# Will this change to a Trainium2 kernel pass its check?

The kernel runs 3 model parts in a row (olmo, olmoed, whisper) on the 8 cores of one Trainium2 chip. It is written with Tile and Bass and kept as a source tree under src/, which a build step joins into one file. The check builds it, runs it in the instruction-level simulator with the race detector on, and compares the outputs with a reference. The source before the change passes.

## The change

~~~diff
--- a/src/common/heads.py
+++ b/src/common/heads.py
@@ -29,8 +29,8 @@
         return y
     def run(self, x, w, names, r=None, before=None):
         self.names = names
-        yield from self.project(x, w, r, before)
-        yield from self.norm_factors(x, w["v"])
+        yield from self.project(x, w, before)
+        yield from self.norm_factors(x, w["v"], r)
         yield from self.weigh()
         heads = []
         for g in range(self.n):
--- a/src/common/layout.py
+++ b/src/common/layout.py
@@ -27,7 +27,7 @@
     ],
 ]
 SMALL = [
-    [("ss_all", 512), ("rows_0", 512), ("rows_1", 512), ("ss", 32), ("factors", 32), ("scales", 32), ("top", 32), ("r", 32), ("factor", 32)],
+    [("ss_all", 512), ("rows_0", 512), ("rows_1", 512), ("ss", 32), ("factors", 32), ("scales", 32), ("top", 32), ("r", 32), ("factor", 32), ("share", 32)],
     [("rows_0", 512), ("top", 32), ("merge_top", 96), ("merge_sum", 96), ("merge_w", 160), ("merge_s", 160), ("merge_r", 96)],
 ]
 GLU = [("clamped", 1024), ("sig", 1024), ("pre", 1024), ("hid", 512), ("hidT_0", 512), ("hidT_1", 512)]
--- a/src/common/queries.py
+++ b/src/common/queries.py
@@ -1,7 +1,6 @@
 from dataclasses import dataclass
 from src.common.consts import ACT, ALU, CORES, F32, P
 from src.common.exchange import ON_ROWS
-from src.common.norms import inverse_root
 from src.common.rope import rotate
 @dataclass
 class HeadsConfig:
@@ -25,18 +24,17 @@
         for j, b in enumerate(blocks):
             self.nc.tensor.transpose(bank[:, j, :], b, self.lane.consts.ident[:])
         return bank
-    def project(self, x, w, r, before):
+    def project(self, x, w, before):
         nc, lane = self.nc, self.lane
         self.ss, self.rot = lane.sb("ss", [P, 2 * self.n], F32), []
         for g in range(self.n):
             yield from before and before(g) or ()
             qk = self.bank(f"qk{g}", [P, 512])
             project(nc, x[g], w["qk"], qk)
-            self.r = r and (yield from r)
             junk = lane.sb("rope_b", [P, 256])
             for i in range(2):
                 out = self.ss[:, 2 * g + i : 2 * g + i + 1]
-                nc.scalar.activation(junk[:], qk[:, 256 * i : 256 * (i + 1)], ACT.Square, scale=1.0 if r is None else self.r, accum_out=out)
+                nc.scalar.activation(junk[:], qk[:, 256 * i : 256 * (i + 1)], ACT.Square, accum_out=out)
             self.rot.append(rotate(lane, qk[:], *self.tables[g](), g))
             yield 4200, 0
     def project_values(self, x, w):
@@ -44,7 +42,7 @@
             v = self.bank(f"v{g}", [P, 256])
             project(self.nc, x[g], w, v)
             self.nc.scalar.activation(self.values[g][:], v[:], ACT.Copy, scale=1.0 if self.r is None else self.r)
-    def norm_factors(self, x, wv):
+    def norm_factors(self, x, wv, r):
         nc, lane, n, c = self.nc, self.lane, self.n, self.lane.consts
         rows = self.bank("row", [2 * n, P])
         nc.tensor.matmul(rows[:], self.ss[:], c.ident32[:], start=True, stop=True)
@@ -53,6 +51,7 @@
         phase, ss = lane.phase, self.names[0]
         phase.gather(ss, mine[:], ON_ROWS)
         lane.close(ss)
+        self.r = r and (yield from r)
         self.project_values(x, wv)
         qT = self.turn("qT", [self.rot[g][:, h, :] for g in range(n) for h in range(2)])
         self.qT = lane.sb("qT", [P, 2 * n, P])
@@ -61,7 +60,12 @@
         total = self.bank("row", [P, 2 * n])
         nc.tensor.matmul(total[:], phase[ss][:], c.pick[2 * n][:], start=True, stop=True)
         f, self.scales = lane.sb("factors", [P, 2 * n], F32), lane.sb("scales", [P, 2, n], F32)
-        inverse_root(lane, f[:], total[:], 2048, self.cfg.eps)
+        share = 1.0 / 2048
+        if self.r is not None:
+            share = lane.sb("share", [P, 1], F32)
+            nc.vector.scalar_tensor_tensor(share[:], self.r, 1.0 / 2048, self.r, op0=ALU.mult, op1=ALU.mult)
+        nc.scalar.activation(f[:], total[:], ACT.Ln, scale=share if self.r is None else share[:], bias=c.eps(self.cfg.eps))
+        nc.scalar.activation(f[:], f[:], ACT.Exp, scale=-0.5)
         if self.r is not None:
             nc.vector.tensor_scalar(f[:], f[:], self.r, None, op0=ALU.mult)
         for g in range(n):
--- a/src/olmoed/stages.py
+++ b/src/olmoed/stages.py
@@ -8,7 +8,10 @@
 def scaled_input(arena, x, gain):
     h = arena.sb("hT_2", [P, 16, P])
     for k in range(16):
-        arena.nc.scalar.mul(h[:, k, :], x[:, k, :], gain[:, k : k + 1])
+        if k % 2:
+            arena.nc.scalar.mul(h[:, k, :], x[:, k, :], gain[:, k : k + 1])
+        else:
+            arena.nc.vector.tensor_scalar(h[:, k, :], x[:, k, :], gain[:, k : k + 1], None, op0=ALU.mult)
     return h
 def input_factor(lane, x):
     nc, c = lane.nc, lane.consts
--- a/src/whisper/block.py
+++ b/src/whisper/block.py
@@ -52,7 +52,7 @@
     def attend(self):
         lane, nc, v = self.lane, self.nc, self.vec
         h = layer_norm(lane, self.x, self.sums, v("g_a"), v("b_a"))
-        yield 300, 2400
+        yield 300, 0
         heads = yield from self_attention(lane, h, self.wt, {"q": v("b_q"), "k": v("b_k")}, self.bias_v, self.q_self, (0, 1, 2, 3, 7))
         y = yield from project_heads(lane, heads, self.wt["o"])
         for k in ("q", "k", "v"):
--- a/src/whisper/selfattn.py
+++ b/src/whisper/selfattn.py
@@ -16,7 +16,7 @@
     for j in range(c.KT):
         nc.tensor.matmul(values[:], x(j), w["v"][j], start=j == 0, stop=j == c.KT - 1)
     nc.vector.tensor_tensor(v[:], values[:], bias_v[:T], op=ALU.add)
-    yield 5000, 500
+    yield 5000, 0
     s = arena.bank(banks[3], [T, c.HEADS, T])
     for j in range(c.HEADS):
         rows = P if j < 4 else 64
@@ -24,10 +24,10 @@
         nc.tensor.matmul(s[:, j, :], q[:rows, j, :], kT[:rows, j // 2, :], start=False, stop=True)
     top, shifted, e = lane.sb("top", [T, c.HEADS], F32), lane0(arena, "shifted", [T, c.HEADS, T], F32), lane0(arena, "weights", [T, c.HEADS, T])
     shifted_exponentials(nc, e[:], shifted[:], s[:], top[:], c.SCALE)
-    yield 700, 1800
+    yield 700, 0
     eT = lane0(arena, "weightsT", [T, c.HEADS, T])
     flip(arena, banks[4], [e[:, j, :] for j in range(c.HEADS)], eT[:], nc.scalar.copy)
-    yield 300, 500
+    yield 300, 0
     sums, mix = arena.bank(banks[0], [P, c.HEADS, T]), arena.bank(banks[1], [P, c.HEADS, T])
     nc.tensor.matmul(sums[:].rearrange("p h t -> p (h t)"), k.ones[:T, :], eT[:].rearrange("p h t -> p (h t)"), start=True, stop=True)
     for j in range(c.HEADS):
~~~

## Review

The diff moves the input-norm factor later in src/common/queries.py, splits a scaling loop over two engines in src/olmoed/stages.py, and changes yields in src/whisper. The first question is what project, norm_factors and the phase code in queries.py look like before the change.

~~~text
$ cat -n src/common/queries.py | sed -n '1,80p'
1	from dataclasses import dataclass
2	from src.common.consts import ACT, ALU, CORES, F32, P
3	from src.common.exchange import ON_ROWS
4	from src.common.norms import inverse_root
5	from src.common.rope import rotate
6	@dataclass
7	class HeadsConfig:
8	    eps: float
9	    scale: float
10	    gap: int
11	    gap_mix: int
12	    banks: dict
13	def project(nc, hT, w, bank):
14	    for k in range(16):
15	        nc.tensor.matmul(bank[:], hT[:, k, :], w[k], start=k == 0, stop=k == 15)
16	    w.done()
17	class Projected:
18	    def __init__(self, lane, cfg, tables, kT, values):
19	        self.lane, self.cfg, self.tables, self.kT, self.values = lane, cfg, tables, kT, values
20	        self.nc, self.n = lane.nc, len(tables)
21	    def bank(self, name, shape, dtype=F32):
22	        return self.lane.arena.bank(self.cfg.banks[name], shape, dtype)
23	    def turn(self, name, blocks):
24	        bank = self.lane.arena.bank(self.cfg.banks[name], [P, len(blocks), P], blocks[0].dtype)
25	        for j, b in enumerate(blocks):
26	            self.nc.tensor.transpose(bank[:, j, :], b, self.lane.consts.ident[:])
27	        return bank
28	    def project(self, x, w, r, before):
29	        nc, lane = self.nc, self.lane
30	        self.ss, self.rot = lane.sb("ss", [P, 2 * self.n], F32), []
31	        for g in range(self.n):
32	            yield from before and before(g) or ()
33	            qk = self.bank(f"qk{g}", [P, 512])
34	            project(nc, x[g], w["qk"], qk)
35	            self.r = r and (yield from r)
36	            junk = lane.sb("rope_b", [P, 256])
37	            for i in range(2):
38	                out = self.ss[:, 2 * g + i : 2 * g + i + 1]
39	                nc.scalar.activation(junk[:], qk[:, 256 * i : 256 * (i + 1)], ACT.Square, scale=1.0 if r is None else self.r, accum_out=out)
40	            self.rot.append(rotate(lane, qk[:], *self.tables[g](), g))
41	            yield 4200, 0
42	    def project_values(self, x, w):
43	        for g in range(self.n):
44	            v = self.bank(f"v{g}", [P, 256])
45	            project(self.nc, x[g], w, v)
46	            self.nc.scalar.activation(self.values[g][:], v[:], ACT.Copy, scale=1.0 if self.r is None else self.r)
47	    def norm_factors(self, x, wv):
48	        nc, lane, n, c = self.nc, self.lane, self.n, self.lane.consts
49	        rows = self.bank("row", [2 * n, P])
50	        nc.tensor.matmul(rows[:], self.ss[:], c.ident32[:], start=True, stop=True)
51	        mine = lane.sb("ss_rows", [2 * n, P], F32)
52	        nc.scalar.copy(mine[:], rows[:])
53	        phase, ss = lane.phase, self.names[0]
54	        phase.gather(ss, mine[:], ON_ROWS)
55	        lane.close(ss)
56	        self.project_values(x, wv)
57	        qT = self.turn("qT", [self.rot[g][:, h, :] for g in range(n) for h in range(2)])
58	        self.qT = lane.sb("qT", [P, 2 * n, P])
59	        nc.vector.tensor_copy(self.qT[:], qT[:])
60	        yield 500, self.cfg.gap
61	        total = self.bank("row", [P, 2 * n])
62	        nc.tensor.matmul(total[:], phase[ss][:], c.pick[2 * n][:], start=True, stop=True)
63	        f, self.scales = lane.sb("factors", [P, 2 * n], F32), lane.sb("scales", [P, 2, n], F32)
64	        inverse_root(lane, f[:], total[:], 2048, self.cfg.eps)
65	        if self.r is not None:
66	            nc.vector.tensor_scalar(f[:], f[:], self.r, None, op0=ALU.mult)
67	        for g in range(n):
68	            k = self.rot[g][:, 2:, :]
69	            nc.vector.tensor_scalar(k, k, f[:, 2 * g + 1 : 2 * g + 2], None, op0=ALU.mult)
70	        for i, s in enumerate((self.cfg.scale, -self.cfg.scale)):
71	            nc.gpsimd.tensor_scalar(self.scales[:, i, :], f[:, 0::2], s, None, op0=ALU.mult)
~~~

The question is who calls scaled_input and input_factor in src/olmoed/stages.py, and whether ALU is imported in that file, since the new branch uses ALU.mult.

~~~text
$ cat -n src/olmoed/stages.py | sed -n '1,80p'
1	import concourse.bass as bass
2	from src.common.consts import ACT, ALU, CORES, F32, P
3	from src.common.glu import glu
4	from src.common.heads import Heads, parts
5	from src.common.norms import inverse_root, own_part, send_own
6	from src.common.reduce import partials_part, send_partials, sum_received
7	from src.olmoed import config, plan
8	def scaled_input(arena, x, gain):
9	    h = arena.sb("hT_2", [P, 16, P])
10	    for k in range(16):
11	        arena.nc.scalar.mul(h[:, k, :], x[:, k, :], gain[:, k : k + 1])
12	    return h
13	def input_factor(lane, x):
14	    nc, c = lane.nc, lane.consts
15	    total = lane.bank("V", [1, P])
16	    for k in range(0, 16, 4):
17	        sq = lane.sb(("sq_a", "sq_b")[k // 4 % 2], [P, 4, P])
18	        nc.scalar.activation(sq[:], x[:, k : k + 4, :], ACT.Square)
19	        for i in range(4):
20	            nc.tensor.matmul(total[:], c.ones[:, :1], sq[:, i, :], start=k + i == 0, stop=k + i == 15)
21	    row = lane.sb("row_0", [1, P], F32)
22	    nc.scalar.copy(row[:], total[:])
23	    yield 1100, 600
24	    return token_factor(lane, row[:], c.ones32[:1, :1])[:]
25	def token_factor(lane, rows, ones):
26	    column = lane.bank("V", [P, 1])
27	    lane.nc.tensor.matmul(column[:], rows, ones, start=True, stop=True)
28	    r = lane.sb("r", [P, 1], F32)
29	    inverse_root(lane, r[:], column[:], 2048, config.EPS)
30	    return r
31	class Block:
32	    def __init__(self, arena, lane, stream, w, vec):
33	        self.arena, self.lane, self.vec = arena, lane, vec
34	        self.weights, self.blocks = plan.attention_weights(stream, w), []
35	    def ask_experts(self, stream, w, experts):
36	        self.blocks = [*self.blocks, *plan.expert_blocks(stream, w, experts)]
37	    def parts(self):
38	        lane = self.lane
39	        return dict(zip(("ss_2", "mix_2"), parts(lane, ("mix_all_2",)))) | {"h": own_part(lane, "h_all_2", 1)}
40	    def late_parts(self):
41	        return {"sum_2": partials_part(self.arena, "rs_in_2")}
42	    def attend(self, x, table, values, pid):
43	        arena, lane, nc, vec = self.arena, self.lane, self.lane.nc, self.vec
44	        h, kT = scaled_input(arena, x, vec["olmoed_g_a"]), arena.sb("kT_2", [P, 2, P])
45	        heads = Heads(lane, config.HEADS, [lambda: table], kT, values)
46	        (mix,) = yield from heads.run([h], self.weights, ("ss_2", "mix_2"), input_factor(lane, x))
47	        y = heads.out_project(0, mix, self.weights["o"])
48	        self.own = own = arena.sb("own", [P, 2, P], F32)
49	        nc.vector.tensor_tensor(own[:], x[:, bass.ds(pid * 2, 2), :], y[:], op=ALU.add)
50	        h = lane.sb("yg_0", [P, 2, P])
51	        for m in range(2):
52	            nc.vector.tensor_scalar(h[:, m, :], own[:, m, :], vec["olmoed_g_m"][:, m : m + 1], None, op0=ALU.mult)
53	        self.h, self.rows = send_own(lane, "h", h, own[:])
54	        yield 3500, config.GAP_SEND
55	    def experts(self, steps, gates):
56	        lane = self.lane
57	        r = token_factor(lane, self.rows[:], lane.consts.ones32[:CORES, :1])
58	        factor = lane.sb("factor", [P, config.EXPERTS], F32)
59	        lane.nc.vector.tensor_scalar(factor[:], gates[:], r[:], None, op0=ALU.mult)
60	        r = r, r[:]
61	        self.accs = []
62	        h = lane.phase["h"], self.h
63	        yield from glu(steps, h, self.blocks, self.accs, r, lambda u: (factor, factor[:, u // 2 : u // 2 + 1]), gap=config.GAP)
64	    def send(self):
65	        lane = self.lane
66	        self.received = send_partials(lane, "sum_2", self.accs, self.arena.sb("rs_out_2", [P, CORES, 256]))
67	        yield 0, 3500
68	    def settle(self):
69	        y = sum_received(self.lane, self.received)
70	        mine = self.arena.sb("own_out", [P, 2, P])
71	        self.lane.nc.vector.tensor_tensor(mine[:], self.own[:], y[:], op=ALU.add)
72	        return mine
~~~

The diff shows SMALL and GLU of the layout whole, but not the groups of LANES or the code that places them. The question is how src/common/layout.py turns these lists into offsets, and what follows the small region that gains 32 bytes.

~~~text
$ cat -n src/common/layout.py | sed -n '1,80p'
1	PAGE = 4096
2	SLOT_BYTES = 8192
3	SLOTS = 16
4	FIXED = [("ident", 256), ("mask", 256), ("ones", 256), ("ones32", 512), ("ident32", 512), ("scalars", 32), ("probe", 32), ("pick_2", 32), ("pick_4", 32)]
5	FIXED += [("vec_1", 128), ("vec_2", 352), ("mem_kT", 4608), ("mem_v", 3840), ("sums_x", 768)]
6	FIXED += [(f"{k}_{i}", 1024) for i in range(3) for k in ("cos_table", "sin_table")]
7	FIXED += [("kT_1", 1024), ("kT_2", 512)] + [(f"values_{i}", 512) for i in range(3)] + [("own", 1024), ("own_out", 512), ("gates", 32)]
8	ROT = [("rot_0", 1024), ("rot_1", 1024), ("qT", 1024)]
9	HEADS = [("pT_0", 512), ("pT_1", 1024), ("mixT_0", 512), ("mixT_1", 512)]
10	TILE = lambda g: [(f"{n}_{g}", 512) for n in ("yg", "sq", "row")]
11	NORM = [("log", 512), ("rbc", 256), ("part0", 1024), ("part1", 1024)]
12	LANES = [
13	    [
14	        ROT + [("rope_a", 1024), ("rope_b", 1024)],
15	        ROT + [("ss_rows", 512)],
16	        ROT + HEADS + [("probs_0", 512), ("probs_1", 1024)],
17	        ROT + HEADS + [("recip_0", 1024), ("recip_1", 1024)],
18	        TILE(0) + TILE(1) + NORM,
19	        [("sq_a", 1024), ("sq_b", 1024)],
20	        [("kT", 576), ("v", 640), ("shifted", 1920), ("weights", 960), ("weightsT", 960), ("inverse", 1920)],
21	        [("cross_0", 1536), ("cross_1", 1536), ("cross_2", 1536), ("crossT_0", 1152), ("crossT_1", 1152), ("partial", 704)],
22	    ],
23	    [
24	        TILE(0) + NORM + [("bias_cv", 640)],
25	        [("heads", 576), ("x", 384), ("squares", 768), ("sums", 768), ("share", 512), ("mean", 384), ("var", 384), ("inv", 384), ("hid_T", 960), ("high", 384), ("low", 384), ("nat", 512)],
26	        [("even", 2560), ("odd", 2560), ("mixed", 1920)],
27	    ],
28	]
29	SMALL = [
30	    [("ss_all", 512), ("rows_0", 512), ("rows_1", 512), ("ss", 32), ("factors", 32), ("scales", 32), ("top", 32), ("r", 32), ("factor", 32)],
31	    [("rows_0", 512), ("top", 32), ("merge_top", 96), ("merge_sum", 96), ("merge_w", 160), ("merge_s", 160), ("merge_r", 96)],
32	]
33	GLU = [("clamped", 1024), ("sig", 1024), ("pre", 1024), ("hid", 512), ("hidT_0", 512), ("hidT_1", 512)]
34	PAGES = [
35	    ["x_nat_0", "mix_all_0", "rs_in_0", "rs_out_2", "nat_2", "rs_out_3"],
36	    ["x_nat_1", "mix_all_1", "y2_all_0", "rs_in_2"],
37	    ["y_all_0", "mix_all_2", "nat_0"],
38	    ["y_all_1", "h_all_2"],
39	    ["rs_in_1", "nat_1"],
40	    ["y2_all_1"],
41	    ["xT_0"],
42	    ["xT_1"],
43	    ["rs_out_0", "hT_2", "rs_out_1", "x4T"],
44	]
45	OVER_PAGES = {
46	    1: [("mix_all_3", 4608), ("x_all_c", 3072), ("x_all_m", 3072), ("partials", 5440), ("sums_c", 768), ("sums_m", 768)],
47	    6: [("bias_v", 640), ("q_self", 960), ("q_cross", 960), ("own_3", 768), ("ln_t", 1920), ("ln_h", 1920), ("vec_rows_2", 256)],
48	    8: [("cos_raw", 384), ("sin_raw", 384), ("gain_rows", 2048), ("vec_rows_1", 256)],
49	}
50	def build_plan():
51	    plan = {}
52	    def put(entries, at, suffix=""):
53	        for name, size in entries:
54	            plan[name + suffix] = (at, size)
55	            at += -(-size // 32) * 32
56	        return at
57	    at = put(FIXED + GLU, 0)
58	    for lane, groups in enumerate(LANES):
59	        at = put(SMALL[lane], at, f".{lane}")
60	        at = max(put(group, at, f".{lane}") for group in groups)
61	    for i, names in enumerate(PAGES):
62	        end = put(OVER_PAGES.get(i, ()), at)
63	        assert end <= at + PAGE * (len(PAGES) - i)
64	        for name in names:
65	            put([(name, PAGE)] if isinstance(name, str) else [(name[0], 2 * PAGE)], at)
66	        at += PAGE
67	    return plan, at
~~~

In layout.py, lane 0 places sq_a and sq_b at the same start as rot_0 and rot_1 (lines 8, 14, 19). That is hazard one: input_factor now runs while rot_0 is live. Hazard two is bank V. The question is where sb and bank are defined.

~~~text
$ grep -rnE 'def (sb|bank|close|lane0|rotate|inverse_root|eps|gather)\b|build_plan|rot_0|rot_\{|input_factor|\.share|"share"' src
src/olmoed/stages.py:13:def input_factor(lane, x):
src/olmoed/stages.py:46:        (mix,) = yield from heads.run([h], self.weights, ("ss_2", "mix_2"), input_factor(lane, x))
src/whisper/selfattn.py:44:def lane0(arena, name, shape, dtype=None):
src/whisper/norm.py:23:    share = lane.sb("share", [c.OWNERS, P], F32)
src/whisper/memory.py:15:    def bank(self):
src/common/queries.py:21:    def bank(self, name, shape, dtype=F32):
src/common/arena.py:6:from src.common.layout import SLOT_BYTES, SLOTS, build_plan
src/common/arena.py:12:        self.plan, self.ring_at = build_plan()
src/common/arena.py:22:    def sb(self, name, shape, dtype=BF16):
src/common/arena.py:29:    def bank(self, n, shape, dtype=F32, banks=1):
src/common/arena.py:32:    def close(self):
src/common/lane.py:7:    def sb(self, name, shape, dtype=BF16):
src/common/lane.py:9:    def bank(self, which, shape, dtype=F32):
src/common/lane.py:14:    def close(self, name):
src/common/consts.py:33:    def eps(self, value, rows=P):
src/common/rope.py:12:def rotate(lane, x, cos, sin, tile):
src/common/rope.py:14:    a, b, out = (lane.sb(t, shape) for t in ("rope_a", "rope_b", f"rot_{tile}"))
src/common/layout.py:8:ROT = [("rot_0", 1024), ("rot_1", 1024), ("qT", 1024)]
src/common/layout.py:25:        [("heads", 576), ("x", 384), ("squares", 768), ("sums", 768), ("share", 512), ("mean", 384), ("var", 384), ("inv", 384), ("hid_T", 960), ("high", 384), ("low", 384), ("nat", 512)],
src/common/layout.py:50:def build_plan():
src/common/exchange.py:14:    def gather(self, name, mine, pattern, i=0):
src/common/exchange.py:18:    def close(self, name):
src/common/norms.py:3:def inverse_root(lane, out, total, count, eps):
~~~

The grep showed input_factor has one caller, stages.py line 46, and rotate allocates rot_{tile} (rope.py line 14). The question is how arena.sb assigns memory.

~~~text
$ cat -n src/common/arena.py | sed -n '1,80p'
1	from contextlib import ExitStack
2	from math import prod
3	import concourse.bass as bass
4	from src.common.consts import BF16, F32, P, Consts
5	from src.common.exchange import Line
6	from src.common.layout import SLOT_BYTES, SLOTS, build_plan
7	BANK_BYTES = 2048
8	SIZES = {BF16: 2, F32: 4}
9	class Arena:
10	    def __init__(self, tc):
11	        self.tc, self.nc = tc, tc.nc
12	        self.plan, self.ring_at = build_plan()
13	        self.stack = ExitStack()
14	        self.sbuf = self.stack.enter_context(tc.tile_pool(name="sbuf", bufs=1))
15	        self.psum = self.stack.enter_context(tc.tile_pool(name="psum", bufs=1, space=bass.MemoryType.PSUM))
16	        self.made, self.line = 0, Line(tc)
17	        self.consts = Consts(self)
18	    def _tile(self, pool, name, shape, dtype, offset):
19	        self.made += 1
20	        name = f"{name.replace('.', '_l')}_{self.made}"
21	        return pool.tile(shape, dtype, name=name, tag=name, offset=offset)
22	    def sb(self, name, shape, dtype=BF16):
23	        at, size = self.plan[name]
24	        assert prod(shape[1:]) * SIZES[dtype] <= size, (name, shape)
25	        return self._tile(self.sbuf, name, shape, dtype, at)
26	    def slot(self, i):
27	        assert i < SLOTS
28	        return self._tile(self.sbuf, f"slot{i}", [P, SLOT_BYTES // 2], BF16, self.ring_at + i * SLOT_BYTES)
29	    def bank(self, n, shape, dtype=F32, banks=1):
30	        assert prod(shape[1:]) * SIZES[dtype] <= banks * BANK_BYTES, shape
31	        return self._tile(self.psum, f"bank{n}", shape, dtype, n * BANK_BYTES)
32	    def close(self):
33	        self.stack.close()
~~~

arena.py line 25 places tiles at fixed offsets. The question is what the pages in docs say on overlapping tiles, last readers and cycles.

~~~text
$ grep -rnE 'overlap|deadlock|cycle|release' docs
(library or docs, not printed)
~~~

The banks given to Lane, which decide what V maps to, are still unseen. The question is where Lane is constructed, and with which banks.

~~~text
$ grep -rnE 'Lane\(|attend\(|Block\(|banks' src
src/olmoed/stages.py:42:    def attend(self, x, table, values, pid):
src/olmoed/config.py:4:HEADS = HeadsConfig(eps=EPS, scale=0.088388348, gap=7000, gap_mix=9500, banks=BANKS)
src/olmoed/plan.py:13:    return [lambda e=e, i=i: Block(*loads[e], WIDTH * i, 2 * i, i == 1) for e in experts for i in range(2)]
src/whisper/selfattn.py:7:def self_attention(lane, h, w, bias, bias_v, q, banks):
src/whisper/selfattn.py:10:    split_queries(nc, q, heads_T(lane, banks[0], w["q"], x, T), bias["q"])
src/whisper/selfattn.py:11:    keys = heads_T(lane, banks[1], w["k"], x, T)
src/whisper/selfattn.py:15:    values = arena.bank(banks[2], [T, c.COLS])
src/whisper/selfattn.py:20:    s = arena.bank(banks[3], [T, c.HEADS, T])
src/whisper/selfattn.py:29:    flip(arena, banks[4], [e[:, j, :] for j in range(c.HEADS)], eT[:], nc.scalar.copy)
src/whisper/selfattn.py:31:    sums, mix = arena.bank(banks[0], [P, c.HEADS, T]), arena.bank(banks[1], [P, c.HEADS, T])
src/whisper/cross.py:17:        s = arena.bank(2 * (j % 3), [T, c.FRAMES], banks=2)
src/whisper/memory.py:11:        self.bias, self.banks = arena.sb("bias_cv.1", [P, c.COLS]), c.MEMORY_BANKS
src/whisper/memory.py:17:        return self.banks[self.turn % 2]
src/whisper/block.py:52:    def attend(self):
src/schedule.py:39:        lane = lambda i, banks, limits: Lane(arena, i, banks, stream, limits)
src/schedule.py:44:        block = olmoed.Block(arena, lane(0, olmoed_config.LANE_BANKS, olmoed_config.LIMITS), stream, w2, vec)
src/schedule.py:46:        last = whisper.Block(arena, lane(1, whisper_config.BANKS, whisper_config.LIMITS), stream, w3, vec3)
src/schedule.py:66:        rest = weave(first.attend(x_nat, weights, [lambda: table(0), lambda: table(1)], values[:2], aside()), memory.fill())
src/schedule.py:77:        finish(weave(block.attend(a.x, made[0], values[2:], pid), side))
src/schedule.py:94:        finish(weave(last.attend(), to_natural(arena, (4, 5), last.input, nat)))
src/common/transpose.py:10:def to_channels(arena, banks, natural, out, tiles=16):
src/common/transpose.py:14:        flip(arena, banks[i % len(banks)], tiles_of(natural, k, n), out[:, k : k + n, :], copies[i % 2])
src/common/transpose.py:16:def to_natural(arena, banks, xT, out, tokens=P, tiles=16):
src/common/transpose.py:19:        bank = arena.bank(banks[i % len(banks)], [P, n, P], BF16)
src/common/queries.py:12:    banks: dict
src/common/queries.py:22:        return self.lane.arena.bank(self.cfg.banks[name], shape, dtype)
src/common/queries.py:24:        bank = self.lane.arena.bank(self.cfg.banks[name], [P, len(blocks), P], blocks[0].dtype)
src/common/arena.py:29:    def bank(self, n, shape, dtype=F32, banks=1):
src/common/arena.py:30:        assert prod(shape[1:]) * SIZES[dtype] <= banks * BANK_BYTES, shape
src/common/lane.py:3:    def __init__(self, arena, index, banks, stream, limits):
src/common/lane.py:5:        self.index, self.banks = index, dict(zip("UV", banks))
src/common/lane.py:10:        return self.arena.bank(self.banks[which], shape, dtype)
src/olmo/stages.py:21:    def attend(self, nats, w, tables, values, aside):
src/olmo/stages.py:55:def store(arena, tile, g, out, banks):
src/olmo/stages.py:57:    yield from to_natural(arena, banks, tile.x, nat)
src/olmo/config.py:5:HEADS = HeadsConfig(eps=EPS, scale=0.088388348, gap=3500, gap_mix=9500, banks=BANKS)
src/olmo/plan.py:15:        out += [Block(gate, up, down, WIDTH * i, 2 * i, i == 1) for i in range(2)]
~~~

lane.py line 5 maps V to the second entry of the banks given to Lane. The grep placed Lane and weave in src/schedule.py at lines 39 to 94. The question is which side generator is woven with the olmoed attention and what banks those lanes use.

~~~text
$ cat -n src/schedule.py | sed -n '1,80p'
1	from src.common.arena import Arena
2	from src.common.consts import ENGINES, P
3	from src.common.glu_steps import Steps
4	from src.common.lane import Lane
5	from src.common.order import chain, finish, weave
6	from src.common.rope import tables
7	from src.common.stream import Stream
8	from src.common.transpose import to_natural
9	from src.common.vectors import Vectors, load_all
10	from src.olmo import config as olmo_config
11	from src.olmo import plan as olmo_plan
12	from src.olmo import stages as olmo
13	from src.olmoed import config as olmoed_config
14	from src.olmoed import stages as olmoed
15	from src.whisper import block as whisper
16	from src.whisper import config as whisper_config
17	from src.whisper import memory as whisper_memory
18	from src.whisper import plan as whisper_plan
19	ORDERED = {ENGINES.PE, ENGINES.Activation, ENGINES.DVE, ENGINES.Pool, ENGINES.SP}
20	def load_rope(arena, w1, w2):
21	    raw = [arena.sb(n, [P, 3, 64]) for n in ("cos_raw", "sin_raw")]
22	    gains = arena.sb("gain_rows", [1, 2, 512])
23	    loads = []
24	    for i, (w, part) in enumerate(((w1, slice(0, 2)), (w2, slice(2, 3)))):
25	        loads += [(t[:, part, :], w[k].rearrange("(g p) e -> p g e", p=P)) for k, t in zip(("cos", "sin"), raw)]
26	        loads += [(gains[:, i, 256 * j : 256 * (j + 1)], w[k].unsqueeze(0)) for j, k in enumerate(("g_qn", "g_kn"))]
27	    load_all(arena.tc, arena.nc.scalar, loads, [*raw, gains], "rope")
28	    return lambda i: tables(arena, i, 5, gains[:, i // 2, :], *(t[:, i, :] for t in raw))
29	def run(tc, ins, outs):
30	    nc = tc.nc
31	    layers = {n: {k.removeprefix(n + "_"): v for k, v in ins.items() if k.startswith(n + "_")} for n in ("olmo", "olmoed", "whisper")}
32	    w1, w2, w3 = layers.values()
33	    with tc.manual_schedule(engines=ORDERED):
34	        arena = Arena(tc)
35	        stream, vec, vec3 = Stream(arena), Vectors(arena, 1), Vectors(arena, 2)
36	        pid = nc.vector.partition_id()
37	        x_nat = [olmo.load_x(arena, w1, 0)]
38	        table = load_rope(arena, w1, w2)
39	        lane = lambda i, banks, limits: Lane(arena, i, banks, stream, limits)
40	        weights = olmo_plan.attention_weights(stream, w1)
41	        stream.mark("start")
42	        memory = whisper_memory.Memory(arena, stream, w3, vec)
43	        blocks = olmo_plan.glu_blocks(stream, w1)
44	        block = olmoed.Block(arena, lane(0, olmoed_config.LANE_BANKS, olmoed_config.LIMITS), stream, w2, vec)
45	        block.ask_experts(stream, w2, range(3))
46	        last = whisper.Block(arena, lane(1, whisper_config.BANKS, whisper_config.LIMITS), stream, w3, vec3)
47	        last.ask_first()
48	        block.ask_experts(stream, w2, [3])
49	        last.ask_rest()
50	        stream.allow("start", -2)
51	        x_nat.append(olmo.load_x(arena, w1, 1))
52	        stream.allow("start", -1)
53	        for name, src in (("olmo_g_a2", w1["g_a2"]), ("olmo_g_m2", w1["g_m2"]), ("olmoed_g_a", w2["g_a"]), ("olmoed_g_m", w2["g_m"]), ("whisper_b_ck", w3["b_ck"])):
54	            vec.add(name, src)
55	        gates = arena.sb("gates", [P, olmoed_config.EXPERTS])
56	        vec.load(nc.sync, [(gates, w2["gates"]), (memory.bias, w3["b_cv"].partition_broadcast(P))])
57	        stream.allow(olmo_config.START)
58	        values, made = [arena.sb(f"values_{i}", [P, 256]) for i in range(3)], []
59	        def aside():
60	            vec.flip(5)
61	            made.append(table(2))
62	            yield 300, 0
63	        first = olmo.Layer(arena, lane(0, olmo_config.LANE_BANKS, olmo_config.LIMITS), vec)
64	        line = arena.line
65	        line.open(first.parts())
66	        rest = weave(first.attend(x_nat, weights, [lambda: table(0), lambda: table(1)], values[:2], aside()), memory.fill())
67	        steps = Steps(arena)
68	        a, b = (olmo.TokenTile(first, g, steps) for g in range(2))
69	        def open_next():
70	            line.open(a.parts(lanes[0]) | block.parts() | b.parts(lanes[1]))
71	            yield 300, 0
72	        lanes = [lane(i, olmo_config.SETTLE_BANKS, c) for i, c in enumerate((olmo_config.SETTLE_LIMITS, {}))]
73	        lanes = [lane(i, olmo_config.SETTLE_BANKS, c) for i, c in enumerate((olmo_config.SETTLE_LIMITS, {}))]
74	        feed = a.feed(blocks, olmo_config.GAP_FEED)
75	        finish(weave(feed, chain(first.attend_second(), open_next(), rest or ())))
76	        side = weave(chain(a.send(lanes[0]), a.settle(lanes[0])), b.feed(blocks, 0))
77	        finish(weave(block.attend(a.x, made[0], values[2:], pid), side))
78	        pause = lambda: iter([(olmoed_config.WAIT, 0)])
79	        stores = [olmo.store(arena, t, g, outs[0], (6, 7)) for g, t in enumerate((a, b))]
80	        def open_last():
~~~

The docs hit is docs/SKILL.md line 167, which points to placed tiles with an offset. The question is which files of docs mention a placed tile or an offset argument.

~~~text
$ grep -rnE 'offset=N|explicit offset|placed (tile|at)|offset=.{0,60}tile|pool\.tile\(.*offset' docs/trainium-docs
(library or docs, not printed)
~~~

The docs grep placed the rule for a hand-placed tile at line 48 of programming-models/02-tile.md. The question is what that section says when an older overlapped tile is read after the newer tile's first write.

~~~text
$ cat -n docs/trainium-docs/programming-models/02-tile.md | sed -n '44,80p'
(library or docs, not printed)
~~~

The question is what the same docs page says on refused or cyclic orders under manual scheduling.

~~~text
$ grep -rnE '[Dd]eadlock|never live|manual_schedule|Manual schedule|slot (is|was)' docs/trainium-docs/programming-models/02-tile.md
(library or docs, not printed)
~~~

02-tile.md, lines 48 and 206, says a first write waits for the last use of earlier tiles on its bytes, and that under manual scheduling the compile ends in a deadlock when the slot an instruction wants is freed solely by one written further on for the same engine. Lane banks for olmoed are named LANE_BANKS in schedule.py line 44. The question is whether src/olmoed/config.py and its banks leave V safe when input_factor runs between row and v0.

~~~text
$ cat -n src/olmoed/config.py | sed -n '1,14p'
1	from src.common.queries import HeadsConfig
2	EPS = 1e-5
3	BANKS = {"qk0": 6, "v0": 7, "row": 7, "qT": 7, "kT": 7, "pT0": 7, "sums0": 6, "mix0": 7, "y0": 6}
4	HEADS = HeadsConfig(eps=EPS, scale=0.088388348, gap=7000, gap_mix=9500, banks=BANKS)
5	LANE_BANKS = (6, 7)
6	EXPERTS = 4
7	GAP_SEND = 8000
8	LIMITS = {}
9	GAP = 300
10	WAIT = 2700
~~~

LANE_BANKS of olmoed is (6, 7), so V is bank 7, and manual_schedule keeps written order on five engines. The question is whether the build stops on the sq_a and rot_0 cycle.

## Verdict

1. The change moves `yield from r` (input_factor, stages.py lines 13-24) from project (queries.py line 35), before rotate, to norm_factors, before project_values.
2. layout.py line 14 places rot_0 and line 19 sq_a at the same start of lane 0, 1024 bytes each; build_plan line 60 starts every group at one offset.
3. Before, the sq_a readers came before the first write of rot_0 (rotate, called at queries.py line 40). Now rot_0 is written first, and its readers still follow, among them the transposes of queries.py line 57 and the multiply at line 69.
4. Main risk: the first Square into sq_a waits for the last use of rot_0 (02-tile.md line 48). On PE, matmuls reading sq_a (stages.py line 20) precede those transposes. schedule.py lines 19 and 33 keep PE in written order. Square waits for the transposes, the transposes for the matmuls, the matmuls for Square: a cycle. Line 206 names the deadlock stop for a slot held up within one engine's order; this cycle over ACT and PE likely stops the build in the same way.
5. Bank 7 serves row, V and v0 (olmoed/config.py lines 3 and 5); the copy of row at queries.py line 52 precedes input_factor, so this order can run.
6. Factor algebra: the share scale r*r/2048 replaces squaring with scale r; sound.
7. Open: the whisper gaps and the engine split in scaled_input were not traced fully; they weigh less than the cycle.

Forecast: deadlock.

## The check

~~~text
tile_stack_olmo_olmoed_whisper.py: 37 modules, 1441 lines
E   concourse.bass_interp.DeadlockException: Deadlock detected!
E   Tile slot4_278_1800 (needed by I-4046, InstRemoteWaitInc from src/common/stream.py:47) is waiting for a slot of tag 'slot4_278' (without tag= or offset=, a tile's tag is its name) of pool 'sbuf' (bufs=1); live tiles on the bytes of that tag's free slots: slot4_129_759.
E   Tile sq_a_l0_262_1695 (needed by I-1696, InstActivation from src/olmoed/stages.py:21) is waiting for a slot of tag 'sq_a_l0_262' (without tag= or offset=, a tile's tag is its name) of pool 'sbuf' (bufs=1); live tiles on the bytes of that tag's free slots: rot_0_l0_258_1683.
E   If tiles on the same bytes must be live at the same time, give one of them other bytes, for example with offset= or a larger ring window.
Core 0 deadlocked waiting for tile slot slot4_278_1800 (space=SB, bytes=1048576, tag=Some("slot4_278_sbuf_97")) in I-4046
Core 0 deadlocked waiting for tile slot sq_a_l0_262_1695 (space=SB, bytes=131072, tag=Some("sq_a_l0_262_sbuf_97")) in I-1696
(cores stuck: [0]; every core's waits and its program are in check.log)
1 failed
~~~

## Finding the cause

The run confirmed the question: the build stops with sq_a of lane 0 waiting on the live rot_0. Its slot4 message is likely a result of the same stall. The forecast left the whisper gaps open. The question is whether sq_a and sq_b on bytes behind ss_rows let the build and the run finish.

The message names sq_a of lane 0, needed by the Square at stages.py line 21, waiting while rot_0 is live. layout.py gave both the same first byte: line 14 starts its group with ROT, line 19 with sq_a. The change moved `yield from r` from project into norm_factors of queries.py, after rotate wrote rot_0 and before the transposes into qT and kT read it. ACT holds the Square until those transposes are done. PE, in written order, has the matmuls of stages.py line 23 on sq_a ahead of those transposes. So each side waits for the other. The move of input_factor set it off. The wait of slot4 in stream.py line 47 is likely a consequence, since the PE never reaches the weights that would free it.

~~~diff
--- a/src/common/layout.py
+++ b/src/common/layout.py
@@ -12,11 +12,10 @@
 LANES = [
     [
         ROT + [("rope_a", 1024), ("rope_b", 1024)],
-        ROT + [("ss_rows", 512)],
+        ROT + [("ss_rows", 512), ("sq_a", 1024), ("sq_b", 1024)],
         ROT + HEADS + [("probs_0", 512), ("probs_1", 1024)],
         ROT + HEADS + [("recip_0", 1024), ("recip_1", 1024)],
         TILE(0) + TILE(1) + NORM,
-        [("sq_a", 1024), ("sq_b", 1024)],
         [("kT", 576), ("v", 640), ("shifted", 1920), ("weights", 960), ("weightsT", 960), ("inverse", 1920)],
         [("cross_0", 1536), ("cross_1", 1536), ("cross_2", 1536), ("crossT_0", 1152), ("crossT_1", 1152), ("partial", 704)],
     ],
~~~

The build likely gets past the Square, since sq_a and sq_b lie at bytes 3584 to 5632 of the lane 0 groups, clear of rot_0 and ss_rows; row_0 starts at 1024, just past rot_0. The group stays below 7680, so the total is unchanged. The check likely passes; the whisper gaps remain the least certain part.

~~~text
tile_stack_olmo_olmoed_whisper.py: 37 modules, 1440 lines
Relative error of output 0 in the simulator: 5.906e-03
Relative error of output 1 in the simulator: 6.335e-03
Relative error of output 2 in the simulator: 7.384e-03
1 passed
~~~

The fix was run again with one part left out at a time (lines of the changed kernel):
- src/common/layout.py:15: needed; without it: E   KeyError: 'sq_a.0'
- src/common/layout.py:19: needed; without it: E   concourse.bass_interp.DeadlockException: Deadlock detected!

## Why

In src/common/layout.py, sq_a and rot_0 of lane 0 started at the same byte. The change moved input_factor from before rotate in src/common/queries.py to after it. The Square into sq_a (src/olmoed/stages.py line 21 after the change) then needed bytes that rot_0 still held for the later transposes into qT. On PE, kept in written order, the matmuls reading sq_a stood ahead of those transposes. The build stopped, naming sq_a and live rot_0. With sq_a and sq_b behind ss_rows the check passed; with their old group left in, it deadlocked. How the slot4 wait arose was not isolated.

In these runs, sq_a on rot_0's bytes held when read before rot_0's first write and failed when used between that write and rot_0's transposes, an order that held once sq_a had other bytes.

Read before the verdict: src/common/queries.py:1-80, src/olmoed/stages.py:1-80, src/common/layout.py:1-80, src/common/arena.py:1-80, src/schedule.py:1-80, docs/trainium-docs/programming-models/02-tile.md:44-80, src/olmoed/config.py:1-14.
